# Will this change to a Trainium2 kernel pass its check?

The kernel runs 3 model parts in a row (whispe, codegen350, persimmon) on the 8 cores of one Trainium2 chip. It is written with Tile and Bass and kept as a source tree under src/, which a build step joins into one file. The check builds it, runs it in the instruction-level simulator with the race detector on, and compares the outputs with a reference. The source before the change passes.

## The change

~~~diff
--- a/src/codegen350/tables.py
+++ b/src/codegen350/tables.py
@@ -1,10 +1,13 @@
 from src.codegen350.config import AUG0
 from src.common.kit import BF
+from src.common.stream import landed
+from src.whispe.config import load
 def widen(K):
     S, m = K.sem, K.mem
     K.pool.wait_ge(S.aug, AUG0)
-    for x, raw in enumerate((m.rcos, m.rsin)):
+    for x, (raw, name) in enumerate(((m.rcos, "rcos"), (m.rsin, "rsin"))):
         K.pool.memset(m.wide[:, x], 1.0 - x).then_inc(S.t2, 1)
+        K.pool.wait_ge(*landed(K, load(name)))
         K.pool.wait_ge(S.t2, x + 1)
         for h in range(2):
             for e in range(2):
@@ -12,9 +15,9 @@
     ins.then_inc(S.t2, 1)
 def turn(K):
     S, m = K.sem, K.mem
-    out = m.bank(7).bitcast(BF)
+    out = m.bank(5).bitcast(BF)
     K.pe.wait_ge(S.t2, 3)
-    K.pe.wait_ge(S.mq, 3)
+    K.pe.wait_ge(S.ex, 18)
     for x in range(2):
         for i in range(4):
             at = 512 * x + 128 * i
--- a/src/common/consts.py
+++ b/src/common/consts.py
@@ -44,8 +44,6 @@
         src = ins[n].rearrange("(r c) -> r c", c=256)
         load(m.vecb[at : at + src.shape[0]], src)
         at += src.shape[0]
-    for t, n in ((m.rcos, "cos"), (m.rsin, "sin")):
-        load(t[:], ins["codegen350_" + n].rearrange("(i p) f -> p i f", p=128))
     load(m.bo1[:], row(w("b_o")))
     load(m.bd12[0:1], row(w("b_down")))
     load(m.bd12[32:33], row(ins["codegen350_b_down"]))
--- a/src/schedule.py
+++ b/src/schedule.py
@@ -52,7 +52,6 @@
     qkv.project_v(K, 2)
     keep(K, 2)
     exchange.hello(K)
-    tables.widen(K)
     K.pe.wait_ge(K.sem.hevv, 4)
     qkv.first_scores(K, 1)
     K.pe.wait_ge(K.sem.qe, 9)
@@ -82,8 +81,6 @@
                 if b == 0:
                     K.pe.wait_ge(K.sem.colv, 1)
                 attention.maxima_row(K, A, b + 1, b + 1, bank=7)
-            if (b, k) == (1, 5):
-                tables.turn(K)
             if (b, k) == (2, 2):
                 oproj.turn(K, 0)
             if (b, k) == (2, 3):
@@ -95,12 +92,14 @@
         if b == 0:
             exchange.wait_hello(K)
         oproj.deal_mix(K, b)
+    tables.widen(K)
 def whispe_ffn(K):
     quadnorm.combine(K, 0)
     oproj.finish(K, 0)
     oproj.turn(K, 1)
     quadnorm.turn(K, 0, 0)
     oproj.project(K, 1)
+    tables.turn(K)
     quadnorm.combine(K, 1)
     oproj.finish(K, 1)
     K.pe.wait_ge(K.sem.tq4, 2)
@@ -249,16 +248,15 @@
     for n in range(4):
         for T in range(2):
             ffn3.down_first(K, n, T)
-            if n and T:
-                out3.add(K, n - 1)
-                if n < 3:
-                    out3.send(K, n - 1)
             if n >= 2 and T:
-                out3.landed_on(K, K.dve, n - 2)
+                out3.add(K, n - 2)
+                out3.send(K, n - 2)
+            if n == 3 and T:
+                out3.landed_on(K, K.dve, 0)
             ffn3.down(K, n, T)
-    out3.send(K, 2)
-    out3.add(K, 3)
-    out3.send(K, 3)
+    for n in (2, 3):
+        out3.add(K, n)
+        out3.send(K, n)
 def landed_rows(K, eng, folds, got):
     for f in folds:
         eng.wait_ge(K.sem.r_y[f], SHARED)
@@ -268,6 +266,7 @@
     K.pool.wait_ge(S.sent, 23 * SENT)
     K.pool.wait_ge(S.sent_p0, 6 * SENT)
     K.pool.wait_ge(S.sent_p1, 4 * SENT)
+    out3.landed_on(K, K.dve, 1)
     out3.landed_on(K, K.dve, 2)
     out3.landed_on(K, K.act, 3)
     K.pool.nop().then_inc(S.fin, 1)
@@ -277,6 +276,7 @@
     stream.stream(K, first.load("wo0"), loads1.loads(K))
     stream.stream(K, second.load("wq"), loads2.loads(K))
     stream.stream(K, third.load("wu0"), loads3.loads(K))
+    K.sp.wait_ge(*quadnorm.arrived(K, 5))
     landed_rows(K, K.sp, (0, 1), K.sem.got0)
 def layers(K):
     S, m = K.sem, K.mem
--- a/src/whispe/config.py
+++ b/src/whispe/config.py
@@ -2,7 +2,7 @@
 NAME = "whispe_"
 BLOCKS, TILES, CHUNKS = 3, 6, 8
 HEADS = Attention(keys=768, causal=False, piece0={0: 0, 1: 6, 2: 12}, score_banks=(0, 2), mix_bank=6)
-LOADS = "x0 x1 wq x2 x3 wk wv x4 x5 wo0 wo1 wo2 wo3 xq0 xq1 xq2 xq3 wu0 wu1 wd0 wd1".split()
+LOADS = "x0 x1 wq x2 x3 wk wv x4 x5 wo0 wo1 wo2 wo3 xq0 xq1 xq2 xq3 wu0 wu1 wd0 wd1 rcos rsin".split()
 def load(name):
     return LOADS.index(name)
 
--- a/src/whispe/ffn.py
+++ b/src/whispe/ffn.py
@@ -21,6 +21,7 @@
     S = K.sem
     K.pe.wait_ge(S.ge, 4 * b + 2)
     if b == 0:
+        K.pe.wait_ge(S.colv, 2)
         K.pe.wait_ge(*landed(K, load("wd0")))
     for n, T in PIECES:
         ffn.down(K, b, n, T, terms(K, b)[:2], stop=False)
--- a/src/whispe/loads.py
+++ b/src/whispe/loads.py
@@ -16,5 +16,6 @@
         *[(m.xq[rows_of(j)], mine[:, :, quarter(j)]) for j in range(4)],
         *[(chunked(m.wu1[:])[:, j : j + 2], wu[:, j : j + 2]) for j in (0, 2)],
         *[(m.wd1[:, k : k + 2], wd[:, k : k + 2]) for k in (0, 2)],
+        *[(t[:], K.ins["codegen350_" + n].rearrange("(i p) f -> p i f", p=128)) for t, n in ((m.rcos, "cos"), (m.rsin, "sin"))],
     ]
 
--- a/src/whispe/oproj.py
+++ b/src/whispe/oproj.py
@@ -13,7 +13,7 @@
     S, m = K.sem, K.mem
     out = quadnorm.chain_bank(K, b).bitcast(BF)[:, 640:896]
     if b == 0:
-        K.pe.wait_ge(S.colv, 2)
+        K.pe.wait_ge(S.mq, 3)
     elif b == 1:
         K.pe.wait_ge(S.mix, 3)
     else:
~~~

## Review

The change moves the rcos and rsin loads, the tables.widen and tables.turn steps, and several waits. The question here is which files make up src/, so that the memory layout, semaphores and streams can be located.

~~~text
$ wc -l src/*
    1 src/NAME
  206 src/build.py
   11 src/codegen350/config.py
   53 src/codegen350/ffn.py
   10 src/codegen350/loads.py
    7 src/codegen350/norm.py
    9 src/codegen350/out.py
   69 src/codegen350/qkv.py
   26 src/codegen350/tables.py
   67 src/common/arena.py
   92 src/common/attention.py
   61 src/common/consts.py
   16 src/common/exchange.py
   38 src/common/ffn.py
   22 src/common/fold.py
   23 src/common/kit.py
   53 src/common/quadnorm.py
   38 src/common/sems.py
   17 src/common/stream.py
   18 src/common/vectors.py
   24 src/main.py
    9 src/persimmon/config.py
   53 src/persimmon/ffn.py
   49 src/persimmon/fuse.py
   21 src/persimmon/loads.py
    8 src/persimmon/norm.py
   32 src/persimmon/out.py
  297 src/schedule.py
    7 src/whispe/config.py
   38 src/whispe/ffn.py
   19 src/whispe/loads.py
   53 src/whispe/norm_in.py
   49 src/whispe/oproj.py
    8 src/whispe/out.py
   74 src/whispe/qkv.py
 1578 total
~~~

The listing showed 1578 lines in all, with src/schedule.py at 297 lines as the file holding the order. The question is what the middle part of the schedule, lines 80 to 159, holds around tables.turn, deal_mix and whispe_ffn.

~~~text
$ cat -n src/schedule.py | sed -n '80,159p'
80	                attention.score_half(K, A, r, r, T)
81	            if (b, k) in ((0, 5), (1, 3)):
82	                if b == 0:
83	                    K.pe.wait_ge(K.sem.colv, 1)
84	                attention.maxima_row(K, A, b + 1, b + 1, bank=7)
85	            if (b, k) == (1, 5):
86	                tables.turn(K)
87	            if (b, k) == (2, 2):
88	                oproj.turn(K, 0)
89	            if (b, k) == (2, 3):
90	                oproj.project(K, 0)
91	        attention.values(K, A, b, b, 4)
92	        if b == 2:
93	            vectors.quad_tables(K)
94	        attention.values(K, A, b, b, 5)
95	        if b == 0:
96	            exchange.wait_hello(K)
97	        oproj.deal_mix(K, b)
98	def whispe_ffn(K):
99	    quadnorm.combine(K, 0)
100	    oproj.finish(K, 0)
101	    oproj.turn(K, 1)
102	    quadnorm.turn(K, 0, 0)
103	    oproj.project(K, 1)
104	    quadnorm.combine(K, 1)
105	    oproj.finish(K, 1)
106	    K.pe.wait_ge(K.sem.tq4, 2)
107	    consts.warm(K, 30, 0)
108	    for m in range(4):
109	        ffn1.up(K, 0, m)
110	        if m == 1:
111	            quadnorm.turn(K, 1, 1)
112	            oproj.turn(K, 2)
113	        if m == 2:
114	            oproj.project(K, 2)
115	    ffn1.down_first(K, 0)
116	    quadnorm.combine(K, 2)
117	    oproj.finish(K, 2)
118	    pieces1(K, 0)
119	    deal1(K, 0)
120	    for m in range(4):
121	        ffn1.up(K, 1, m)
122	        if m == 0:
123	            quadnorm.turn(K, 2, 2)
124	        if m % 2:
125	            fuse.chunk(K, m // 2)
126	    ffn1.down_first(K, 1)
127	    fuse.chunk(K, 2)
128	    pieces1(K, 1)
129	    deal1(K, 1)
130	    out1.add(K, 0)
131	    norm2.read(K, 0)
132	    fuse.columns(K)
133	    for m in range(4):
134	        ffn1.up(K, 2, m)
135	        if m == 1:
136	            quadnorm.combine(K, 3)
137	            norm2.finish(K, 0)
138	            fuse.chunk(K, 3)
139	    quadnorm.turn(K, 3, 0)
140	    fuse.chunk(K, 4)
141	    ffn1.down_first(K, 2)
142	    out1.add(K, 1)
143	    norm2.read(K, 1)
144	    pieces1(K, 2)
145	    quadnorm.combine(K, 4)
146	    norm2.finish(K, 1)
147	def pieces1(K, b):
148	    for n, T in ffn1.PIECES:
149	        ffn1.down(K, b, n, T)
150	def deal1(K, b):
151	    for n in range(2):
152	        ffn1.deal(K, b, n)
153	def codegen(K):
154	    A = second.HEADS
155	    qkv2.project(K, 0, range(2))
156	    quadnorm.turn(K, 4, 1)
157	    qkv2.project(K, 0, range(2, 3))
158	    qkv2.take(K, 0)
159	    qkv2.rotate(K, 0)
~~~

Lines 81 to 97 put tables.turn before (2, 2) of the rounds and deal_mix last; the change puts widen after deal_mix 2 and turn after oproj.project 1. The question is where src/common/arena.py places rcos, rsin, wide and rope tables, and what shares their bytes.

~~~text
$ cat -n src/common/arena.py | sed -n '1,67p'
1	from math import prod
2	from concourse import mybir
3	from src.common.kit import BF, F32
4	BASE, TOP = 16512, 229344
5	def lay(at, *rows):
6	    plan = {}
7	    for name, shape, dtype in rows:
8	        plan[name] = (shape, dtype, at)
9	        at += (prod(shape[1:]) * (4 if dtype == F32 else 2) + 31) // 32 * 32
10	    return plan, at
11	A, END_A = lay(
12	    BASE,
13	    ("x", [128, 6, 1024], BF), ("h1", [128, 8, 768], BF),
14	    ("wq1", [128, 8, 128], BF), ("wk1", [128, 8, 128], BF), ("wv1", [128, 8, 128], BF),
15	    ("bv1", [1, 128], BF), ("bo1", [1, 1024], BF),
16	)
17	A2, _ = lay(BASE, ("tmp3", [128, 2, 1024], BF))
18	A3, END_A3 = lay(BASE, ("wd3", [128, 8, 2048], BF))
19	B, END_B = lay(END_A, ("wo1", [128, 8, 1024], BF), ("wu1", [128, 8, 512], BF), ("wd1", [128, 4, 1024], BF))
20	B2, END_B2 = lay(
21	    END_A,
22	    ("w3", [128, 8, 1024], BF),
23	    ("turn_q", [128, 2, 256], BF), ("turn_1", [128, 2, 256], F32), ("turn_2", [128, 2, 256], F32), ("turn_v", [128, 256], BF),
24	    ("relu3", [128, 4, 256], F32), ("bd3", [1, 2048], BF), ("brow", [128, 1024], BF),
25	)
26	C, END_C = lay(
27	    END_B,
28	    ("wq2", [128, 8, 128], BF), ("wk2", [128, 8, 128], BF), ("wv2", [128, 8, 128], BF),
29	    ("wo2", [128, 1024], BF), ("wu2", [128, 8, 512], BF), ("wd2", [128, 4, 1024], BF),
30	)
31	D, END_D = lay(END_C, ("wu3", [128, 16, 1024], BF))
32	E, END_E = lay(
33	    END_D,
34	    ("ident", [128, 128], BF), ("ones", [128, 128], BF), ("sel", [128, 2, 32], BF),
35	    ("quad", [128, 4, 32], F32), ("mask_qk", [128, 128], BF), ("mask_kq", [128, 128], BF),
36	    ("swap", [128, 128], BF), ("s16", [128, 16], F32), ("s32", [128, 32], F32), ("half", [128, 1], F32),
37	    ("veca", [9, 256], BF), ("vecb", [24, 256], BF), ("cola", [128, 4, 9], F32), ("colb", [128, 4, 24], F32),
38	    ("bd12", [33, 1024], BF),
39	    ("vecq", [128, 256], BF), ("spread", [128, 128], BF), ("tableq", [128, 4, 256], BF),
40	    ("cos", [128, 512], BF), ("sin", [128, 512], BF), ("rcos", [128, 4, 16], BF), ("rsin", [128, 4, 16], BF),
41	    ("stat1", [128, 6, 2, 6], F32), ("mv1", [128, 6, 2], F32), ("rstd1", [128, 6], F32),
42	    ("qn", [128, 768], BF), ("kn", [128, 768], BF), ("qa", [128, 2, 768], BF), ("ka", [128, 2, 768], BF), ("v", [128, 6, 2, 65], BF),
43	    ("mcol", [128, 2, 4], BF), ("mpart", [128, 2, 2], BF), ("pT", [128, 4, 2, 256], BF), ("rsum", [128, 4], F32),
44	    ("mix", [128, 5, 2, 128], BF), ("mixT", [128, 2, 256], BF), ("mixg", [32, 3, 8, 128], BF), ("mixgT", [128, 2, 8, 32], BF), ("xq", [128, 3, 256], BF), ("z", [128, 3, 256], F32),
45	    ("stat", [128, 6, 6], F32), ("mv", [128, 6, 2], F32), ("var", [128, 6], F32), ("rstd", [128, 6], F32),
46	    ("cent", [128, 2, 256], F32), ("hq", [128, 2, 256], BF), ("hT", [128, 6, 256], BF),
47	    ("every", [128, 3, 8, 256], BF), ("hid", [128, 2, 4, 256], BF), ("part", [128, 2, 2, 1024], BF), ("pe", [128, 3, 2, 1024], BF),
48	    ("y", [128, 5, 256], BF), ("y3", [128, 4, 128], BF),
49	)
50	E1, _ = lay(E["mixg"][2], ("bcol", [128, 16, 32], BF), ("bup3", [128, 8], F32))
51	E0, _ = lay(E["pe"][2], ("wide", [128, 2, 4, 128], BF))
52	PRELUDE = ("s16", "s32", "veca")
53	assert A3["wd3"][2] + 6 * 4096 <= A["wq1"][2]
54	assert END_A3 <= END_A and END_B2 <= END_B and END_E <= TOP, (END_A3 - END_A, END_B2 - END_B, END_E - TOP)
55	class Arena:
56	    def __init__(self, nc, stack):
57	        stack.enter_context(nc.sbuf_tensor("arena", [128, TOP - BASE], mybir.dt.uint8))
58	        self.psum = stack.enter_context(nc.psum_tensor("banks", [128, 8 * 512], F32))
59	        self.placed = []
60	        for plan in (A, A2, A3, B, B2, C, D, E, E0, E1):
61	            for name, (shape, dtype, at) in plan.items():
62	                t = nc.alloc_sbuf_tensor_at(name, shape, dtype, offset=at)
63	                setattr(self, name, t)
64	                if name not in PRELUDE:
65	                    self.placed.append(t)
66	    def bank(self, i, n=1):
67	        return self.psum[:, 512 * i : 512 * (i + n)]
~~~

Line 51 of src/common/arena.py lays wide, [128, 2, 4, 128] BF, on the first bytes of pe; rcos and rsin in E are otherwise their own. The question is what tables.widen and tables.turn write, wait for and increment in src/codegen350/tables.py.

~~~text
$ cat -n src/codegen350/tables.py | sed -n '1,26p'
1	from src.codegen350.config import AUG0
2	from src.common.kit import BF
3	def widen(K):
4	    S, m = K.sem, K.mem
5	    K.pool.wait_ge(S.aug, AUG0)
6	    for x, raw in enumerate((m.rcos, m.rsin)):
7	        K.pool.memset(m.wide[:, x], 1.0 - x).then_inc(S.t2, 1)
8	        K.pool.wait_ge(S.t2, x + 1)
9	        for h in range(2):
10	            for e in range(2):
11	                ins = K.pool.tensor_copy(out=m.wide[:, x, :, 64 * h + e : 64 * h + 32 : 2], in_=raw[:])
12	    ins.then_inc(S.t2, 1)
13	def turn(K):
14	    S, m = K.sem, K.mem
15	    out = m.bank(7).bitcast(BF)
16	    K.pe.wait_ge(S.t2, 3)
17	    K.pe.wait_ge(S.mq, 3)
18	    for x in range(2):
19	        for i in range(4):
20	            at = 512 * x + 128 * i
21	            ins = K.pe.transpose(out[:, at : at + 128], m.wide[:, x, i, :], m.ident[:])
22	    ins.then_inc(S.tab, 1)
23	    K.dve.wait_ge(S.tab, 1)
24	    for x, table in enumerate((m.cos, m.sin)):
25	        ins = K.dve.tensor_copy(out=table[:], in_=out[:, 512 * x : 512 * x + 512])
26	    ins.then_inc(S.colv, 1)
~~~

src/codegen350/tables.py lines 15 to 26 showed transposes on K.pe into bank 7, copies on K.dve, then colv + 1. The hazards are bank 5 sharing, wide against pe, the ex and colv counts, and engine order. The question is which banks and semaphores src/common/attention.py uses.

~~~text
$ cat -n src/common/attention.py | sed -n '1,80p'
1	from dataclasses import dataclass
2	from src.common.kit import ACT, ALU, AX, BF, block, heads
3	SCALE = 0.125
4	@dataclass(frozen=True)
5	class Attention:
6	    keys: int
7	    causal: bool
8	    piece0: dict
9	    score_banks: tuple
10	    mix_bank: int
11	    def chunks(self, b):
12	        return min(2 * b + 2, self.keys // 128) if self.causal else self.keys // 128
13	    def first(self, b, k):
14	        return max(0, 128 * k - 256 * b) if self.causal else 0
15	def score_half(K, A, r, b, T, banks=None, after=None):
16	    S, m, banks = K.sem, K.mem, banks or A.score_banks
17	    q0 = 256 * b + 128 * T
18	    top = q0 + 128 if A.causal else A.keys
19	    out = [m.bank(banks[h], 2 if A.keys > 512 else 1) for h in range(2)]
20	    K.pe.wait_ge(S.mx, 4 * r + 2 * T if after is None else after)
21	    spans = [(k, min(top, k + 512)) for k in range(0, top, 512)]
22	    for k0, k1 in spans:
23	        for h in range(2):
24	            last = not A.causal and k1 == top
25	            ins = K.pe.matmul(out[h][:, k0:k1], lhsT=m.qn[heads(h), q0 : q0 + 128], rhs=m.kn[heads(h), k0:k1], start=True, stop=not A.causal or k1 < top)
26	            if last:
27	                ins.then_inc(S.sc, 1)
28	    if A.causal:
29	        for h in range(2):
30	            K.pe.matmul(out[h][:, q0:top], lhsT=m.ident[:], rhs=m.mask_qk[:], start=False, stop=True).then_inc(S.sc, 1)
31	    K.dve.wait_ge(S.sc, 4 * r + 2 * T - 2)
32	    width = 1024 if A.keys > 512 else 512
33	    step = (banks[1] - banks[0]) * 512 // width
34	    first = banks[0] * 512 // width
35	    both = m.psum[:].rearrange("q (x k) -> q x k", k=width)[:, first : first + step + 1 : step, 0:top]
36	    K.dve.tensor_reduce(out=m.mcol[:, r % 2, T::2], in_=both, axis=AX.X, op=ALU.max, negate=True).then_inc(S.mx, 2)
37	def maxima_row(K, A, r, b, bank=None):
38	    S, m, n = K.sem, K.mem, A.piece0[r]
39	    out = m.bank(4 + n % 2 if bank is None else bank).bitcast(BF)[64:65, 0:512]
40	    K.pe.wait_ge(S.mx, 4 * r + 4)
41	    if n >= 2 and bank is None:
42	        K.pe.wait_ge(S.ex, n - 1)
43	    for i in range(4):
44	        ins = K.pe.transpose(out[:, 128 * i : 128 * i + 128], m.mcol[:, r % 2, i : i + 1], m.ident[:])
45	    ins.then_inc(S.mr, 1)
46	    K.act.wait_ge(S.mr, r + 1)
47	    K.act.copy(out=m.qa[64:65, :, block(b)], in_=out.rearrange("o (h q) -> o h q", h=2)).then_inc(S.mq, 1)
48	def piece(K, A, r, b, k):
49	    S, m, n, f = K.sem, K.mem, A.piece0[r] + k, A.first(b, k)
50	    bank = m.bank(4 + n % 2)
51	    if k == 0:
52	        K.pe.wait_ge(S.mq, r + 1)
53	    if n >= 2:
54	        K.pe.wait_ge(S.ex, n - 1)
55	    diagonal = A.causal and 128 * k >= 256 * b
56	    K.pe.matmul(bank[:, 0:256], lhsT=m.ident[:], rhs=m.qn[:, 0:256], start=True, stop=True)
57	    for h in range(2):
58	        at = 256 * h + f
59	        ins = K.pe.matmul(bank[:, at : 256 * h + 256], lhsT=m.ka[:, h, 128 * k : 128 * k + 128], rhs=m.qa[:, h, 256 * b + f : 256 * b + 256], start=True, stop=not diagonal)
60	        if diagonal:
61	            ins = K.pe.matmul(bank[:, at : at + 128], lhsT=m.ident[:], rhs=m.mask_kq[:], start=False, stop=True)
62	    ins.then_inc(S.s2, 1)
63	    K.act.wait_ge(S.s2, n + 1)
64	    if n >= 4:
65	        K.act.wait_ge(S.av, n - 3)
66	    both = bank.rearrange("k (h q) -> k h q", h=2)
67	    K.act.activation(out=m.pT[:, n % 4, :, f:256], in_=both[:, :, f:256], func=ACT.Exp, scale=SCALE).then_inc(S.ex, 1)
68	def values(K, A, r, b, k):
69	    S, m, n = K.sem, K.mem, A.piece0[r] + k
70	    bank = m.bank(A.mix_bank)
71	    K.pe.wait_ge(S.ex, n + 1)
72	    if k == 0 and r:
73	        K.pe.wait_ge(S.mix, r)
74	        if r == 4:
75	            K.pe.wait_ge(S.mg, 4)
76	    for T in range(2):
77	        if A.causal and 128 * k >= 256 * b + 128 * (T + 1):
78	            continue
79	        for h in range(2):
80	            ins = K.pe.matmul(
~~~

Lines 48 to 67 of src/common/attention.py put piece n in bank 4 + n % 2 and count ex per piece; piece0 is 0, 6, 12, so piece (2, 5) is number 17 in bank 5 and its exponential is ex 18. The question is which banks, engines and waits src/whispe/oproj.py uses around the new turn.

~~~text
$ cat -n src/whispe/oproj.py | sed -n '1,49p'
1	from src.common import quadnorm
2	from src.common.attention import mix
3	from src.common.exchange import HERE, deal_tokens
4	from src.common.kit import ALU, BF, quarter, rows_of
5	from src.common.stream import landed
6	from src.whispe.config import HEADS, load
7	def deal_mix(K, b):
8	    S, m = K.sem, K.mem
9	    mix(K, HEADS, b, b)
10	    K.pool.wait_ge(S.mix, b + 1)
11	    deal_tokens(K, m.mixg[:, b], m.mix[:, b], S.r_mix[b])
12	def turn(K, b):
13	    S, m = K.sem, K.mem
14	    out = quadnorm.chain_bank(K, b).bitcast(BF)[:, 640:896]
15	    if b == 0:
16	        K.pe.wait_ge(S.colv, 2)
17	    elif b == 1:
18	        K.pe.wait_ge(S.mix, 3)
19	    else:
20	        K.pe.wait_ge(S.hs, 1)
21	    K.pe.wait_ge(S.r_mix[b], HERE)
22	    for s in range(8):
23	        ins = K.pe.transpose(out[:, 32 * s : 32 * s + 32], m.mixg[:, b, s, :], m.ident[0:32, 0:32])
24	    ins.then_inc(S.mt, 1)
25	    K.dve.wait_ge(S.mt, b + 1)
26	    K.dve.tensor_copy(out=m.mixgT[:, b % 2], in_=out.rearrange("p (s t) -> p s t", s=8)).then_inc(S.mg, 1)
27	def project(K, b):
28	    S, m, out = K.sem, K.mem, quadnorm.chain_bank(K, b)[:, 0:256]
29	    if b == 0:
30	        for j in range(4):
31	            K.dve.wait_ge(*landed(K, load(f"xq{j}")))
32	    K.pe.wait_ge(S.mg, b + 1)
33	    for j in range(4):
34	        K.pe.matmul(out[rows_of(j)], lhsT=m.ones[0:1, 0:32], rhs=m.bo1[0:1, quarter(j)], start=True, stop=False)
35	    for s in range(8):
36	        if b == 0 and s % 2 == 0:
37	            K.pe.wait_ge(*landed(K, load(f"wo{s // 2}")))
38	        for j in range(4):
39	            ins = K.pe.matmul(out[rows_of(j)], lhsT=m.mixgT[:, b % 2, s, :], rhs=m.wo1[:, s, quarter(j)], start=False, stop=s == 7)
40	    ins.then_inc(S.zp, 1)
41	    K.dve.wait_ge(S.zp, b + 1)
42	    K.dve.tensor_tensor(out=m.z[:, b, :], in0=out, in1=m.xq[:, b, :], op=ALU.add).then_inc(S.zc, 1)
43	    K.dve.wait_ge(S.zc, b + 1)
44	    quadnorm.read(K, b, m.z[:, b, :])
45	def finish(K, b):
46	    m = K.mem
47	    if b == 0:
48	        K.dve.wait_ge(K.sem.tq4, 2)
49	    quadnorm.finish(K, b, m.z[:, b, :], m.tableq[:, 0, :], m.tableq[:, 1, :])
~~~

src/whispe/oproj.py showed turn on quadnorm.chain_bank(K, b) columns 640 to 895 as BF and, for b 0, the wait on colv 2 that the diff replaces by mq 3. The bank number stays hidden in quadnorm. The question is what chain_bank returns, who uses it, and what arrived(K, 5) waits for in src/common/quadnorm.py.

~~~text
$ cat -n src/common/quadnorm.py | sed -n '1,53p'
1	from src.common.exchange import HERE, gather
2	from src.common.kit import ALU, BF, EPS
3	DV0 = 12
4	def chain_bank(K, q):
5	    return K.mem.bank(7 if q in (0, 2) else 6)
6	def read(K, q, src):
7	    S, st, mv = K.sem, K.mem.stat[:, q, :], K.mem.mv[:, q, :]
8	    K.dve.bn_stats(out=st, in_=src).then_inc(S.dv, 1)
9	    K.dve.wait_ge(S.dv, DV0 + 4 * q + 1)
10	    K.dve.bn_aggr(out=mv, in_=st).then_inc(S.dv, 1)
11	    K.dve.wait_ge(S.dv, DV0 + 4 * q + 2)
12	    K.dve.scalar_tensor_tensor(out=mv[:, 1:2], in0=mv[:, 0:1], scalar=mv[:, 0:1], in1=mv[:, 1:2], op0=ALU.mult, op1=ALU.add).then_inc(S.cmb, 1)
13	def combine(K, q):
14	    S, m = K.sem, K.mem
15	    K.pe.wait_ge(S.cmb, q + 1)
16	    K.pe.matmul(chain_bank(K, q)[:, 256:258], lhsT=m.quad[:].rearrange("k j t -> k (j t)"), rhs=m.mv[:, q, :], start=True, stop=True).then_inc(S.cmo, 1)
17	def finish(K, q, src, gain=None, bias=None):
18	    S, m = K.sem, K.mem
19	    mom = chain_bank(K, q)[:, 256:258]
20	    cent, out, var, rstd = m.cent[:, q % 2, :], m.hq[:, q % 2, :], m.var[:, q : q + 1], m.rstd[:, q : q + 1]
21	    K.dve.wait_ge(S.cmo, q + 1)
22	    K.dve.tensor_scalar(out=var, in0=mom[:, 0:1], scalar1=mom[:, 0:1], scalar2=mom[:, 1:2], op0=ALU.mult, op1=ALU.subtract).then_inc(S.dv, 1)
23	    K.dve.wait_ge(S.dv, DV0 + 4 * q + 3)
24	    K.dve.tensor_scalar(out=var, in0=var, scalar1=-1.0, scalar2=EPS, op0=ALU.mult, op1=ALU.add).then_inc(S.vr, 1)
25	    K.pool.wait_ge(S.vr, q + 1)
26	    K.pool.tensor_tensor(out=rstd, in0=var, in1=m.half[:], op=ALU.pow).then_inc(S.pw, 1)
27	    if gain is not None:
28	        K.dve.scalar_tensor_tensor(out=cent, in0=src, scalar=mom[:, 0:1], in1=gain, op0=ALU.subtract, op1=ALU.mult).then_inc(S.dv, 1)
29	        K.dve.wait_ge(S.dv, DV0 + 4 * q + 4)
30	    K.dve.wait_ge(S.pw, q + 1)
31	    if q >= 2:
32	        K.dve.wait_ge(S.tq, q - 1)
33	    if gain is not None:
34	        K.dve.scalar_tensor_tensor(out=out, in0=cent, scalar=rstd, in1=bias, op0=ALU.mult, op1=ALU.add).then_inc(S.hq, 1)
35	    else:
36	        K.dve.tensor_scalar(out=out, in0=src, scalar1=mom[:, 0:1], scalar2=rstd, op0=ALU.subtract, op1=ALU.mult).then_inc(S.hq, 1)
37	def turn(K, q, slot):
38	    S, m = K.sem, K.mem
39	    out = chain_bank(K, q).bitcast(BF)[:, 640:896]
40	    K.pe.wait_ge(S.hq, q + 1)
41	    for u in range(2):
42	        t = K.pe.transpose(out[:, 128 * u : 128 * u + 128], m.hq[:, q % 2, u:256:2], m.ident[:])
43	    t.then_inc(S.tq, 1)
44	    K.act.wait_ge(S.tq, q + 1)
45	    K.act.copy(out=m.hT[:, q, :], in_=out).then_inc(S.hs, 1)
46	    K.pool.wait_ge(S.hs, q + 1)
47	    gather(K, m.every[:, slot], m.hT[:, q, :], S.r_h[q])
48	def gathered(K, slot, c):
49	    j, u = divmod(c, 2)
50	    at = 32 * (4 * u + j)
51	    return K.mem.every[:, slot, :, at : at + 32]
52	def arrived(K, q):
53	    return K.sem.r_h[q], HERE
~~~

src/common/quadnorm.py showed chain_bank as bank 7 for q 0 and 2 and bank 6 otherwise, so the old turn and oproj.turn(K, 0) shared bank 7; arrived returns r_h[q] with HERE. The question is which PSUM banks src/common/ffn.py gives up and down, for bank 5.

~~~text
$ cat -n src/common/ffn.py | sed -n '1,38p'
1	from src.common.exchange import deal_rows
2	from src.common.kit import ACT, halves_first
3	def slot_of(K, t):
4	    return K.mem.bank(t % 4 // 2)[:, 256 * (t % 2) : 256 * (t % 2) + 256]
5	def up(K, t, m, weight, chunks, rhs):
6	    S = K.sem
7	    if t >= 4 and t % 2 == 0:
8	        K.pe.wait_ge(S.ge, t - 2)
9	    for c in range(chunks):
10	        ins = K.pe.matmul(slot_of(K, t), lhsT=weight[:, c, 128 * m : 128 * m + 128], rhs=rhs(c), start=c == 0, stop=c == chunks - 1)
11	    ins.then_inc(S.up, 1)
12	def gelu(K, t, bias, hid):
13	    K.act.wait_ge(K.sem.up, t + 2 - t % 2)
14	    K.act.activation(out=halves_first(hid), in_=slot_of(K, t), func=ACT.Gelu_apprx_tanh, bias=bias).then_inc(K.sem.ge, 1)
15	def down(K, i, n, T, terms, start=True, stop=True):
16	    S, d = K.sem, 4 * i + 2 * n + T
17	    e = d // 2
18	    if e >= 2 and start:
19	        K.pe.wait_ge((S.ea, S.ev)[T], e - 1)
20	    for k, (l, r) in enumerate(terms):
21	        ins = K.pe.matmul(
22	            K.mem.bank(2 + d % 4), lhsT=l[:, 128 * T : 128 * T + 128], rhs=r[:, 512 * n : 512 * n + 512],
23	            start=start and k == 0, stop=stop and k == len(terms) - 1,
24	        )
25	    if stop:
26	        ins.then_inc(S.dn, 1)
27	def keep(K, i, n, T, dst, sent=()):
28	    S, d = K.sem, 4 * i + 2 * n + T
29	    eng = (K.act, K.dve)[T]
30	    for gate in sent:
31	        eng.wait_ge(*gate)
32	    eng.wait_ge(S.dn, d + 1)
33	    (K.act.copy if T == 0 else K.dve.tensor_copy)(out=dst, in_=K.mem.bank(2 + d % 4)).then_inc((S.ea, S.ev)[T], 1)
34	def deal(K, i, n, dst, src, arrival, sent):
35	    S, e = K.sem, 2 * i + n
36	    K.pool.wait_ge(S.ea, e + 1)
37	    K.pool.wait_ge(S.ev, e + 1)
38	    deal_rows(K, dst, src, arrival, sent)
~~~

src/common/ffn.py gives up banks 0 and 1 and down bank 2 + d % 4, so bank 5 is first met at d = 3. A further hazard is now clear: wide lies on pe slot 0, which likely receives rows from other cores. The question is what deal_rows, gather and deal_tokens in src/common/exchange.py write and wait for.

~~~text
$ cat -n src/common/exchange.py | sed -n '1,16p'
1	from src.common.kit import CORES
2	HERE, SHARED, SENT = 16, 32, 16
3	def hello(K):
4	    K.pool.remote_sem_update_broadcast(K.sem.hello, K.sem.sent, bir_kernel_barrier=CORES)
5	def wait_hello(K):
6	    K.pool.wait_ge(K.sem.hello, HERE)
7	def _send(K, dst, src, arrival, sent, **pattern):
8	    K.pool.remote_dma_broadcast_einops(dst, src, remote_sem=arrival, local_sem=sent, **pattern)
9	def gather(K, dst, src, arrival):
10	    _send(K, dst, src, arrival, K.sem.sent, repeat="R p f -> S p R f")
11	def deal_tokens(K, dst, src, arrival):
12	    _send(K, dst, src, arrival, K.sem.sent, rearrange="R (S p) T c -> S (T p) R c")
13	def deal_rows(K, dst, src, arrival, sent):
14	    _send(K, dst, src, arrival, sent, rearrange="R (S p) T f -> S (R p) T f")
15	def place_rows(K, dst, src, arrival):
16	    _send(K, dst, src, arrival, K.sem.sent, repeat="R (j t) c -> S (R t) (j c)", sizes={"j": 4})
~~~

src/common/exchange.py lines 7 to 14 showed deal_rows as a pool broadcast into dst on the receivers, so pe slot 0 on one core is written by others. The question is which waits src/whispe/ffn.py puts between the arrival of h blocks and deal(K, 0, n) on a sender.

~~~text
$ cat -n src/whispe/ffn.py | sed -n '1,38p'
1	from src.common import ffn, quadnorm
2	from src.common.stream import landed
3	from src.whispe.config import CHUNKS, load
4	PIECES = ((0, 0), (0, 1), (1, 0), (1, 1))
5	def up(K, b, m):
6	    if m == 0:
7	        K.pe.wait_ge(*quadnorm.arrived(K, b))
8	        if b == 0:
9	            K.pe.wait_ge(*landed(K, load("wu0")))
10	            K.pe.wait_ge(*landed(K, load("wu1")))
11	            K.act.wait_ge(K.sem.colv, 1)
12	    ffn.up(K, 4 * b + m, m, K.mem.wu1, CHUNKS, lambda c: quadnorm.gathered(K, b, c))
13	    if m % 2:
14	        if (b, m) == (2, 1):
15	            K.act.wait_ge(K.sem.dn, 4)
16	        for t in (m - 1, m):
17	            ffn.gelu(K, 4 * b + t, K.mem.colb[:, 2 + t % 2, t // 2 : t // 2 + 1], K.mem.hid[:, b % 2, t, :])
18	def terms(K, b):
19	    return [(K.mem.hid[:, b % 2, k, :], K.mem.wd1[:, k, :]) for k in range(4)]
20	def down_first(K, b):
21	    S = K.sem
22	    K.pe.wait_ge(S.ge, 4 * b + 2)
23	    if b == 0:
24	        K.pe.wait_ge(*landed(K, load("wd0")))
25	    for n, T in PIECES:
26	        ffn.down(K, b, n, T, terms(K, b)[:2], stop=False)
27	def down(K, b, n, T):
28	    S, mem = K.sem, K.mem
29	    if (n, T) == (0, 0):
30	        K.pe.wait_ge(S.ge, 4 * b + 4)
31	        if b == 0:
32	            K.pe.wait_ge(*landed(K, load("wd1")))
33	    ffn.down(K, b, n, T, terms(K, b)[2:], start=False)
34	    sent = [(S.sent_p0, 32)] if b == 2 and n == 0 else []
35	    ffn.keep(K, b, n, T, mem.part[:, b % 2, T, 512 * n : 512 * n + 512], sent)
36	def deal(K, b, n):
37	    S, mem, half = K.sem, K.mem, slice(512 * n, 512 * n + 512)
38	    ffn.deal(K, b, n, mem.pe[:, b, :, half], mem.part[:, b % 2, :, half], S.r_p[b][n], (S.sent_p0, S.sent_p1)[b % 2])
~~~

src/whispe/ffn.py lines 7 to 11 and 22 to 38 showed up(K, 0) waiting r_h[0] and no wait on r_h[1] before deal(K, 0, n). A remote write into wide may therefore be unordered with tables.turn. Still open are colv, aug, mq and ex counts. The question is which lines of src increment or wait on those and on r_h and arrived.

~~~text
$ grep -rnE '(S|sem)\.(colv|aug|mq|tab|tq4|tp4|r_h|r_mix|ex)\b|arrived\(' src
src/schedule.py:63:    K.pe.wait_ge(K.sem.aug, 12)
src/schedule.py:83:                    K.pe.wait_ge(K.sem.colv, 1)
src/schedule.py:106:    K.pe.wait_ge(K.sem.tq4, 2)
src/schedule.py:165:    K.pool.wait_ge(*quadnorm.arrived(K, 4))
src/common/vectors.py:6:        K.pe.matmul(m.bank(a)[:, 0:256], lhsT=m.spread[rows_of(a)][0:4], rhs=m.vecq[rows_of(a)][0:4], start=True, stop=True).then_inc(S.tp4, 1)
src/common/vectors.py:8:        K.act.wait_ge(S.tp4, a + 2)
src/common/vectors.py:9:        K.act.copy(out=m.tableq[:, a : a + 2, :], in_=m.bank(a, 2).rearrange("p (a c) -> p a c", a=2)[:, :, 0:256]).then_inc(S.tq4, 1)
src/common/vectors.py:18:    K.dve.tensor_copy(out=m.colb[:], in_=out[:, 0:128].rearrange("p (v r) -> p v r", v=4)[:, :, 0:24]).then_inc(S.colv, 1)
src/common/quadnorm.py:47:    gather(K, m.every[:, slot], m.hT[:, q, :], S.r_h[q])
src/common/quadnorm.py:52:def arrived(K, q):
src/common/quadnorm.py:53:    return K.sem.r_h[q], HERE
src/common/attention.py:42:        K.pe.wait_ge(S.ex, n - 1)
src/common/attention.py:47:    K.act.copy(out=m.qa[64:65, :, block(b)], in_=out.rearrange("o (h q) -> o h q", h=2)).then_inc(S.mq, 1)
src/common/attention.py:52:        K.pe.wait_ge(S.mq, r + 1)
src/common/attention.py:54:        K.pe.wait_ge(S.ex, n - 1)
src/common/attention.py:67:    K.act.activation(out=m.pT[:, n % 4, :, f:256], in_=both[:, :, f:256], func=ACT.Exp, scale=SCALE).then_inc(S.ex, 1)
src/common/attention.py:71:    K.pe.wait_ge(S.ex, n + 1)
src/whispe/ffn.py:7:        K.pe.wait_ge(*quadnorm.arrived(K, b))
src/whispe/ffn.py:11:            K.act.wait_ge(K.sem.colv, 1)
src/whispe/qkv.py:49:        K.pool.tensor_copy(out=apart[0:64, h, block(b)], in_=dst[heads(h), block(b)]).then_inc(S.aug, 1)
src/whispe/oproj.py:11:    deal_tokens(K, m.mixg[:, b], m.mix[:, b], S.r_mix[b])
src/whispe/oproj.py:16:        K.pe.wait_ge(S.colv, 2)
src/whispe/oproj.py:21:    K.pe.wait_ge(S.r_mix[b], HERE)
src/whispe/oproj.py:48:        K.dve.wait_ge(K.sem.tq4, 2)
src/persimmon/fuse.py:26:    K.pe.wait_ge(S.mq, 5)
src/persimmon/norm.py:7:    K.pool.wait_ge(K.sem.aug, 20)
src/persimmon/ffn.py:11:        K.pe.wait_ge(*quadnorm.arrived(K, 5))
src/codegen350/tables.py:5:    K.pool.wait_ge(S.aug, AUG0)
src/codegen350/tables.py:17:    K.pe.wait_ge(S.mq, 3)
src/codegen350/tables.py:22:    ins.then_inc(S.tab, 1)
src/codegen350/tables.py:23:    K.dve.wait_ge(S.tab, 1)
src/codegen350/tables.py:26:    ins.then_inc(S.colv, 1)
src/codegen350/ffn.py:46:        K.pe.wait_ge(S.ex, 24)
src/codegen350/qkv.py:8:    K.pe.wait_ge(*quadnorm.arrived(K, 3 + b))
src/codegen350/qkv.py:36:        K.pool.wait_ge(S.colv, 2)
src/codegen350/qkv.py:37:        K.dve.wait_ge(S.colv, 2)
src/codegen350/qkv.py:40:        K.pool.wait_ge(S.aug, AUG0 + 4)
src/codegen350/qkv.py:56:            K.pool.tensor_copy(out=dst[0:64, h, block(b)], in_=src[heads(h), block(b)]).then_inc(S.aug, 1)
src/codegen350/qkv.py:69:    K.pe.wait_ge(K.sem.aug, AUG0 + 8)
~~~

The last grep answered the counts: colv is raised in src/common/vectors.py:18 and tables.py:26, ex and mq in attention.py. It showed no wait of another core on colv or tab.

## Verdict

1. The change streams rcos and rsin as loads 21 and 22, moves widen behind deal_mix, and moves turn behind oproj.project(K, 1) in bank 5.
2. Bank 5: ex 18 follows piece 17 (12 + 5). The next user, down d = 3, follows the new colv 2 wait in down_first(K, 0). Bank 7: mq 3 follows the last maxima copy. Both banks are closed.
3. out3: each add, send and landed_on still occurs once per n. The extra sp wait on r_h[5] stands behind all streamed loads.
4. wide lies on the first 2 * 4 * 128 * 2 = 2048 bytes of pe (arena.py:51), which is slot 0, T 0. Other cores write it through deal(K, 0, n).
5. Before, turn stood ahead of oproj.turn(K, 0) on PE, so the r_h[0] send covered the reads. Now quadnorm.turn(K, 0, 0) precedes tables.turn on PE.
6. A sender reaches deal1(K, 0) after r_h[0] and r_mix 0 to 2. r_h[1] is first awaited in up(K, 1, 0), after that deal. Nothing it awaits follows the receiver's transposes of wide; colv 2 is local. Widen itself is covered: it stands on Pool ahead of the pow that raises pw, and the waits on pw, hq, tq and hs lead from there back to Pool ahead of the gather.
7. The remote write and the reads are unordered: the weightiest risk, and it fires if order is judged.

Forecast: data race.

## The check

~~~text
tile_stack_whispe_codegen350_persimmon.py: 33 modules, 1409 lines
E   concourse.bass_interp.WorkerRaceCondition: Worker process crashed during simulation: 1 (exit code 1), 2 (exit code 1), 3 (exit code 1), 4 (exit code 1), 5 (exit code 1), 6 (exit code 1), 7 (exit code 1), 8 (exit code 1)
E   Worker 1 raised bass_rust.RaceCondition: Multi-core race on timed_kernel/pe_171: prior op issued by core 0, current op issued by core 4 (detected on core 0)
E   WRITE(timed_kernel/pe_171) without proper synchronization with prior op READ(timed_kernel/wide_174) which is core 0 PE instruction #488, but this WRITE is only synchronized with core 0 PE instructions through #451.
E   Prior Instruction I-1263 :  PE Matmult wait:S[ex]>=18 out=[dt.bfloat16@banks_set+5120:[[8192, 128], [1, 128]]] in=[dt.bfloat16@timed_kernel/ident_121_set:[[128, 128], [1, 128]], dt.bfloat16@timed_kernel/wide_174_set:[[1024, 128], [1, 128]]] start_tensor_calc=True stop_tensor_calc=True is_transpose=True tile_size=(128, 128) tile_position=(0, 0)  layer=timed_kernel
E   Current Instruction I-1469 :  PL RemoteDMABroadcastHostgenTriggerAnt wait:S[ev]>=1 out=[dt.bfloat16@timed_kernel/pe_171_set:[[6144, 128], [1024, 2], [1, 512]]] in=[dt.bfloat16@timed_kernel/part_170_set:[[4096, 128], [1024, 2], [1, 512]]] contiguous_bytes=1024 remote_sem=192 remote_sem_name=r_p00 local_sem_update=SyncUpdate(sync_type='semaphore', id=172, ant_name='sent_p0', update_mode='sem-add-imm', update_value=16, update_reg=None) src_stride_d=4194304 src_stride_i=262144 src_stride_j=2048 dst_stride_s=4194304 dst_stride_i=262144 dst_stride_j=2048 dim_i=16 dim_j=2 dst_shared=False cce=0 cce_dtype=0 replica_group_size=8 port_peer_only=False  layer=timed_kernel
E   Prior READ AP: PhysicalAccessPattern(ap=[[1024, 128], [1, 128]], offset=0, dtype=dt.bfloat16, dynamic_ap_info=None, memref='timed_kernel/wide_174', memsetref='timed_kernel/wide_174_set', shape_register=None, bass_ap=None)
E   Current WRITE AP: PhysicalAccessPattern(ap=[[6144, 16], [1024, 2], [1, 512]], offset=393216, dtype=dt.bfloat16, dynamic_ap_info=None, memref='timed_kernel/pe_171', memsetref='timed_kernel/pe_171_set', shape_register=None, bass_ap=None)
E   Shadow view of prior READ:736
E   Shadow view of current WRITE:898
E   Prior Instruction Traceback:
E     File "test_sim_stack_whispe_codegen350_persimmon.py", line 1161, in test_tile_stack_whispe_codegen350_persimmon
E       _rtest()
E     File "test_sim_stack_whispe_codegen350_persimmon.py", line 867, in test_tile_stack_whispe_codegen350_persimmon
E       _ret = tile_stack_whispe_codegen350_persimmon_kernel(tc, ins, outs)
E     File "src/main.py:24, in tile_stack_whispe_codegen350_persimmon_kernel
E       schedule__layers(K)
E     File "src/schedule.py:289, in schedule__layers
E       schedule__whispe_ffn(K)
E     File "src/schedule.py:102, in schedule__whispe_ffn
E       codegen350_tables__turn(K)
E     File "src/codegen350/tables.py:24, in codegen350_tables__turn
E       ins = K.pe.transpose(out[:, at : at + 128], m.wide[:, x, i, :], m.ident[:])
E   Current Instruction Traceback:
E     File "test_sim_stack_whispe_codegen350_persimmon.py", line 1161, in test_tile_stack_whispe_codegen350_persimmon
E       _rtest()
E     File "test_sim_stack_whispe_codegen350_persimmon.py", line 867, in test_tile_stack_whispe_codegen350_persimmon
E       _ret = tile_stack_whispe_codegen350_persimmon_kernel(tc, ins, outs)
E     File "src/main.py:24, in tile_stack_whispe_codegen350_persimmon_kernel
E       schedule__layers(K)
E     File "src/schedule.py:289, in schedule__layers
E       schedule__whispe_ffn(K)
E     File "src/schedule.py:118, in schedule__whispe_ffn
E       schedule__deal1(K, 0)
E     File "src/schedule.py:151, in schedule__deal1
E       whispe_ffn__deal(K, b, n)
E     File "src/whispe/ffn.py:39, in whispe_ffn__deal
E       common_ffn__deal(K, b, n, mem.pe[:, b, :, half], mem.part[:, b % 2, :, half], S.r_p[b][n], (S.sent_p0, S.sent_p1)[b % 2])
E     File "src/common/ffn.py:38, in common_ffn__deal
E       common_exchange__deal_rows(K, dst, src, arrival, sent)
E     File "src/common/exchange.py:14, in common_exchange__deal_rows
...
E       K.pool.remote_dma_broadcast_einops(dst, src, remote_sem=arrival, local_sem=sent, **pattern)
E     File "concourse/bass.py", line 830, in remote_dma_broadcast_einops
E   (The other workers' errors are in this exception's `raised`, and on stderr.)
1 failed
~~~

## Finding the cause

The run showed that on core 0 a write to pe from core 4 is synchronized with core 0 PE through #451, while the transpose of wide is #488. The question is whether check.log names other tensors or other races for the remaining workers.

~~~text
$ grep -rnE 'race on|without proper|WRITE\(|READ\(|Worker [0-9] raised|Deadlock|deadlock' check.log
31:bass_rust.RaceCondition: Multi-core race on timed_kernel/pe_171: prior op issued by core 4, current op issued by core 1 (detected on core 4)
99:bass_rust.RaceCondition: Multi-core race on timed_kernel/pe_171: prior op issued by core 1, current op issued by core 4 (detected on core 1)
167:bass_rust.RaceCondition: Multi-core race on timed_kernel/pe_171: prior op issued by core 5, current op issued by core 4 (detected on core 5)
235:bass_rust.RaceCondition: Multi-core race on timed_kernel/pe_171: prior op issued by core 3, current op issued by core 4 (detected on core 3)
303:bass_rust.RaceCondition: Multi-core race on timed_kernel/pe_171: prior op issued by core 6, current op issued by core 4 (detected on core 6)
371:bass_rust.RaceCondition: Multi-core race on timed_kernel/pe_171: prior op issued by core 0, current op issued by core 4 (detected on core 0)
439:bass_rust.RaceCondition: Multi-core race on timed_kernel/pe_171: prior op issued by core 7, current op issued by core 4 (detected on core 7)
507:bass_rust.RaceCondition: Multi-core race on timed_kernel/pe_171: prior op issued by core 2, current op issued by core 4 (detected on core 2)
574:E   Worker 1 raised bass_rust.RaceCondition: Multi-core race on timed_kernel/pe_171: prior op issued by core 0, current op issued by core 4 (detected on core 0)
575:E   WRITE(timed_kernel/pe_171) without proper synchronization with prior op READ(timed_kernel/wide_174) which is core 0 PE instruction #488, but this WRITE is only synchronized with core 0 PE instructions through #451.
~~~

The log showed a race line for each of the eight cores, and all eight name pe; in this listing the read of wide is printed for Worker 1 alone. The base of the persimmon load numbers was left open before the run. The question is whether src/persimmon/config.py follows the longer list.

~~~text
$ cat -n src/persimmon/config.py | sed -n '1,9p'
1	from src.codegen350.config import LOADS as SECOND
2	from src.whispe.config import LOADS as FIRST
3	NAME = "persimmon_"
4	CHUNKS, TILES, PIECES = 8, 8, 4
5	BLOCK = 5
6	TILE0 = 20
7	LOADS = [*(f"wu{c + 8 * f}" for c in range(8) for f in range(2)), *(f"wd{k}{n}" for k in range(8) for n in range(2)), "bd"]
8	def load(name):
9	    return len(FIRST) + len(SECOND) + LOADS.index(name)
~~~

src/persimmon/config.py line 9 answered the open question: its numbers add len(FIRST) and len(SECOND), so they follow the longer list. The question for this run is whether placing wide on slot 1 of pe, 2 * 1024 * 2 = 4096 bytes further on, orders the remote writes behind tables.turn.

The detector names a remote write to pe from deal1(K, 0) (src/schedule.py:118, r_p00) against the PE transpose that reads wide in tables.turn (schedule.py:102), PE instruction #488, while the writer knows PE through #451. arena.py:51 lays wide on pe slot 0. The change moved tables.turn behind quadnorm.turn(K, 0, 0), so the r_h[0] send no longer covers the reads, and the sender awaits r_h[1] no earlier than up(K, 1, 0), after deal1(K, 0). Slot 1 is first written by deal1(K, 1), which follows up(K, 1, 0) and its wait on r_h[1]. That send comes from quadnorm.turn(K, 1, 1), which stands behind tables.turn on PE. Placing wide on slot 1 therefore orders the accesses and keeps the schedule of the change.

~~~diff
--- a/src/common/arena.py
+++ b/src/common/arena.py
@@ -48,7 +48,7 @@
     ("y", [128, 5, 256], BF), ("y3", [128, 4, 128], BF),
 )
 E1, _ = lay(E["mixg"][2], ("bcol", [128, 16, 32], BF), ("bup3", [128, 8], F32))
-E0, _ = lay(E["pe"][2], ("wide", [128, 2, 4, 128], BF))
+E0, _ = lay(E["pe"][2] + 4096, ("wide", [128, 2, 4, 128], BF))
 PRELUDE = ("s16", "s32", "veca")
 assert A3["wd3"][2] + 6 * 4096 <= A["wq1"][2]
 assert END_A3 <= END_A and END_B2 <= END_B and END_E <= TOP, (END_A3 - END_A, END_B2 - END_B, END_E - TOP)
~~~

The kernel likely passes: the race between pe and wide goes away, since the first remote writers of slot 1 wait for r_h[1] from each core, sent after its transposes of wide. No second race is expected from the lines read.

~~~text
tile_stack_whispe_codegen350_persimmon.py: 33 modules, 1409 lines
Relative error of output 0 in the simulator: 3.332e-03
Relative error of output 1 in the simulator: 4.742e-03
Relative error of output 2 in the simulator: 5.692e-03
1 passed
~~~

## Why

In src/common/arena.py, wide lay on slot 0 of pe, which deal1(K, 0) fills on other cores by remote writes. The change moved tables.turn, whose PE transposes read wide, behind quadnorm.turn(K, 0, 0), the source of the r_h[0] send. A sender waits for r_h[0] before deal1(K, 0), but for r_h[1] only afterwards, in up(K, 1, 0). The first run raised RaceCondition: the write was synchronized with core 0 PE through #451, while the read was #488. With wide moved to slot 1, which deal1(K, 1) fills after that wait for r_h[1], and nothing else altered, the check passed.

In these runs, the reads of wide held where they stood on PE ahead of the quadnorm.turn whose r_h send the slot's first remote writers awaited, and raced where they stood behind it.

Read before the verdict: src/schedule.py:80-159, src/common/arena.py:1-67, src/codegen350/tables.py:1-26, src/common/attention.py:1-80, src/whispe/oproj.py:1-49, src/common/quadnorm.py:1-53, src/common/ffn.py:1-38, src/common/exchange.py:1-16, src/whispe/ffn.py:1-38.
